# Will this change to a Trainium2 kernel pass its check?

The kernel runs 3 model parts in a row (dcn, ernie, nllbd) on the 8 cores of one Trainium2 chip. It is written with Tile and Bass and kept as a source tree under src/, which a build step joins into one file. The check builds it, runs it in the instruction-level simulator with the race detector on, and compares the outputs with a reference. The source before the change passes.

## The change

~~~diff
--- a/src/common/kit.py
+++ b/src/common/kit.py
@@ -17,7 +17,7 @@
         self.model.bank_of = self.arena.bank_of
         self.flags: set[str] = set()
         self.chain = None
-        self.left: dict[str, float] = {}
+        self.ranks: dict[str, int] = {}
         self.stream, self.pipeline = Stream(self, loads), Pipeline(self)
         self.sb, self.ring = self.arena.sb, self.arena.ring
         self.exchanges: dict[str, float] = {}
@@ -35,7 +35,7 @@
         self.log.append((stage, self.model.now))
         self.stream.pump()
     def stage(self, name: str, groups):
-        self.chain.left = self.left.get(name, self.chain.left)
+        self.chain.rank = self.ranks.get(name, self.chain.rank)
         self.enter(name)
         yield from groups
         self.flags.add(name)
--- a/src/common/weave.py
+++ b/src/common/weave.py
@@ -9,9 +9,8 @@
         except StopIteration as end:
             return end.value
 class Chain:
-    def __init__(self, name: str, groups):
-        self.name, self.groups, self.done, self.group = name, groups, False, None
-        self.left = 0.0
+    def __init__(self, name: str, groups, rank: int):
+        self.name, self.groups, self.rank, self.done, self.group = name, groups, rank, False, None
     def trace(self) -> None:
         self.group = next(self.groups, None)
         self.done = self.group is None
@@ -28,13 +27,13 @@
     for chain in chains:
         trace(chain)
     while any(not c.done for c in chains):
-        waiting = sorted(((c.start(model, kit.flags), -c.left, i) for i, c in enumerate(chains) if not c.done))
-        start, left, i = waiting[0]
+        waiting = sorted(((c.start(model, kit.flags), -c.rank, i) for i, c in enumerate(chains) if not c.done))
+        start, rank, i = waiting[0]
         chain = chains[i]
         assert start < float("inf"), [(c.name, c.group) for c in chains]
         engine, *rest = chain.group
         if engine != AFTER:
-            rivals = [w for w in waiting if w[1] < left and chains[w[2]].group[0] != AFTER]
+            rivals = [w for w in waiting if w[1] < rank and chains[w[2]].group[0] != AFTER]
             for other_start, _, j in sorted(rivals, key=lambda w: w[1]):
                 patience = min(PATIENCE, rest[0]) if chains[j].group[0] == engine else SAME
                 if other_start < start + patience:
--- a/src/plan.py
+++ b/src/plan.py
@@ -6,21 +6,21 @@
 from src.nllbd import plan as nllbd
 LONG = [
     ("dcn.in", 0, 8), ("dcn.c0", 8, 13), ("dcn.d1", 12, 22), ("dcn.d2", 21, 36), ("dcn.c1", 25, 36),
-    ("dcn.d3", 35, 40), ("dcn.c2", 39, 52), ("ernie.norm", 51, 63), ("nllbd.mem", 60, 66), ("ernie.qkv.a", 63, 75),
-    ("ernie.attn.a", 72, 79), ("ernie.o.a", 76, 82), ("ernie.x1.a", 79, 94), ("ernie.up.a", 91, 117),
-    ("ernie.down.a", 114, 123), ("ernie.out.a", 120, 131), ("nllbd.in", 128, 150), ("nllbd.qkv", 147, 152),
-    ("nllbd.attn", 149, 156), ("nllbd.o", 153, 179), ("nllbd.cq", 176, 187), ("nllbd.cattn", 184, 192),
-    ("nllbd.co", 189, 202), ("nllbd.up", 199, 208), ("nllbd.down", 205, 211), ("nllbd.out", 208, 214),
-    ("end", 214, 214),
+    ("dcn.d3", 35, 40), ("dcn.c2", 39, 52), ("ernie.norm", 51, 63), ("nllbd.mem", 60, 66), ("ernie.qkv.a", 63, 79),
+    ("ernie.attn.a", 76, 87), ("ernie.o.a", 84, 92), ("ernie.x1.a", 89, 101), ("ernie.up.a", 98, 125),
+    ("ernie.down.a", 122, 131), ("ernie.out.a", 128, 138), ("nllbd.in", 135, 155), ("nllbd.qkv", 152, 157),
+    ("nllbd.attn", 154, 160), ("nllbd.o", 157, 169), ("nllbd.cq", 166, 174), ("nllbd.cattn", 171, 179),
+    ("nllbd.co", 176, 189), ("nllbd.up", 186, 194), ("nllbd.down", 191, 199), ("nllbd.out", 196, 217),
+    ("end", 204, 217),
 ]
 HEAVY = [
-    ("ernie.attn.e", 74, 88), ("ernie.attn.b", 85, 104), ("ernie.attn.c", 101, 123), ("ernie.x1.b", 120, 146),
-    ("ernie.x1.c", 143, 175), ("ernie.out.b", 172, 197), ("ernie.out.c", 194, 217), ("end.fill", 214, 214),
+    ("ernie.attn.e", 69, 84), ("ernie.attn.b", 81, 116), ("ernie.attn.c", 113, 131), ("ernie.x1.b", 128, 140),
+    ("ernie.x1.c", 137, 183), ("ernie.out.b", 180, 207), ("ernie.out.c", 204, 207), ("end.fill", 204, 217),
 ]
 LIGHT = [
-    ("nllbd.ckv", 83, 84), ("ernie.qkv.e", 63, 77), ("ernie.qkv.b", 74, 97), ("ernie.qkv.c", 94, 104),
-    ("ernie.o.b", 101, 119), ("ernie.o.c", 116, 146), ("ernie.up.b", 143, 169), ("ernie.down.b", 166, 175),
-    ("ernie.up.c", 172, 185), ("ernie.down.c", 182, 214),
+    ("nllbd.ckv", 81, 82), ("ernie.qkv.e", 63, 72), ("ernie.qkv.b", 69, 92), ("ernie.qkv.c", 89, 116),
+    ("ernie.o.b", 113, 131), ("ernie.o.c", 128, 140), ("ernie.up.b", 137, 174), ("ernie.down.b", 171, 183),
+    ("ernie.up.c", 180, 203), ("ernie.down.c", 200, 217),
 ]
 STAGES = [Stage(*s, chain) for chain, stages in enumerate((LONG, HEAVY, LIGHT)) for s in stages]
 FIRST, LAST = "dcn.in", "end"
--- a/src/schedule.py
+++ b/src/schedule.py
@@ -21,13 +21,10 @@
     "ernie.hT.all.a": 8.5, "ernie.osum.in.a": 6.0, "ernie.h2T.all.a": 6.0, "ernie.part.in.a": 5.0,
     "nllbd.in": 5.0, "nllbd.mix.own": 4.5, "nllbd.mix.cross": 4.5, "nllbd.part.in": 4.0,
 }
-LEFT = {
-    "ernie.norm": 200, "nllbd.mem": 90, "ernie.qkv.a": 100, "ernie.attn.a": 99, "ernie.o.a": 98, "ernie.x1.a": 78, "ernie.up.a": 70,
-    "ernie.out.a": 60, "nllbd.in": 56, "nllbd.qkv": 48, "nllbd.attn": 46, "nllbd.o": 38, "nllbd.cq": 33, "nllbd.cattn": 30,
-    "nllbd.co": 22, "nllbd.up": 18, "nllbd.down": 14, "nllbd.out": 7,
-    "ernie.attn.e": 95, "ernie.attn.b": 94, "ernie.attn.c": 85, "ernie.x1.b": 75, "ernie.x1.c": 60, "ernie.out.b": 20, "ernie.out.c": 14,
-    "nllbd.ckv": 40, "ernie.qkv.e": 96, "ernie.qkv.b": 97, "ernie.qkv.c": 90, "ernie.o.b": 84, "ernie.o.c": 72, "ernie.up.b": 54,
-    "ernie.down.b": 44, "ernie.up.c": 38, "ernie.down.c": 30,
+RANKS = {
+    **{f"ernie.{name}": 8 for name in ("attn.e", "attn.b", "attn.c", "x1.b", "x1.c", "out.b", "out.c")},
+    **{f"ernie.{name}": 6 for name in ("qkv.e", "qkv.b", "qkv.c", "o.b", "o.c")},
+    **{name: 3 for name in ("nllbd.ckv", "ernie.up.b", "ernie.down.b", "ernie.up.c", "ernie.down.c")},
 }
 def run(tc, ins, outs) -> None:
     with tc.sbuf_pool(name="sbuf", bufs=1) as sbuf, tc.psum_pool(name="psum", bufs=1) as psum, tc.manual_schedule():
@@ -38,13 +35,11 @@
         with exchange.opened(kit, landings) as kit.net:
             dcn(kit)
             kit.exchanges, kit.outputs = EXCHANGES, make_outputs(kit)
-            kit.left = LEFT
-            weave(kit, [Chain("long", long_chain(kit)), Chain("heavy", heavy_chain(kit)), Chain("light", light_chain(kit))])
+            kit.ranks = RANKS
+            weave(kit, [Chain("long", long_chain(kit), 5), Chain("heavy", heavy_chain(kit), 8), Chain("light", light_chain(kit), 6)])
             kit.enter("end.fill")
-            kit.outputs["out1.c"].send()
-            kit.outputs["out1.c"].own()
+            kit.outputs["out1.c"].finish(fence=True)
             nllbd_leave.finish(kit)
-            kit.outputs["out1.c"].finish(fence=True)
         kit.enter("end")
         print("LOG", kit.model.free[PE], [(n, round(t, 1)) for n, t in kit.log])
 def make_outputs(kit) -> dict:
@@ -155,6 +150,9 @@
     for name in ("out1.e", "out1.b"):
         kit.outputs[name].finish()
     yield from stage("ernie.out.c", ernie_leave.run(kit, low, C))
+    yield POOL, 0.1
+    kit.outputs["out1.c"].send()
+    kit.outputs["out1.c"].own()
 def light_chain(kit):
     ring, stage, landed = kit.ring(3, 3), kit.stage, kit.net.landed
     yield AFTER, "nllbd.mem"
~~~

## Review

The diff replaces the LEFT priorities with RANKS in src/schedule.py, redraws the stage spans in src/plan.py, and moves the send and own of out1.c. This look reads src/schedule.py from line 28 on, with the weave call at line 42. In what order does the long chain yield its stages?

~~~text
$ cat -n src/schedule.py | sed -n '28,107p'
28	    "ernie.attn.e": 95, "ernie.attn.b": 94, "ernie.attn.c": 85, "ernie.x1.b": 75, "ernie.x1.c": 60, "ernie.out.b": 20, "ernie.out.c": 14,
29	    "nllbd.ckv": 40, "ernie.qkv.e": 96, "ernie.qkv.b": 97, "ernie.qkv.c": 90, "ernie.o.b": 84, "ernie.o.c": 72, "ernie.up.b": 54,
30	    "ernie.down.b": 44, "ernie.up.c": 38, "ernie.down.c": 30,
31	}
32	def run(tc, ins, outs) -> None:
33	    with tc.sbuf_pool(name="sbuf", bufs=1) as sbuf, tc.psum_pool(name="psum", bufs=1) as psum, tc.manual_schedule():
34	        kit = Kit(tc, ins, outs, sbuf, psum, plan.STAGES, plan.slots(), plan.loads())
35	        kit.vec = Vectors(kit, plan.GROUPS)
36	        landings = {name: kit.sb(name)[:] for name in plan.LANDINGS}
37	        landings |= {name: outputs.landing(kit, name, *sizes) for name, sizes in OUTPUTS.items()}
38	        with exchange.opened(kit, landings) as kit.net:
39	            dcn(kit)
40	            kit.exchanges, kit.outputs = EXCHANGES, make_outputs(kit)
41	            kit.left = LEFT
42	            weave(kit, [Chain("long", long_chain(kit)), Chain("heavy", heavy_chain(kit)), Chain("light", light_chain(kit))])
43	            kit.enter("end.fill")
44	            kit.outputs["out1.c"].send()
45	            kit.outputs["out1.c"].own()
46	            nllbd_leave.finish(kit)
47	            kit.outputs["out1.c"].finish(fence=True)
48	        kit.enter("end")
49	        print("LOG", kit.model.free[PE], [(n, round(t, 1)) for n, t in kit.log])
50	def make_outputs(kit) -> dict:
51	    y0, ya, yb, yc = (kit.sb(name) for name in ("dcn.y", "ernie.y.a", "ernie.y.b", "ernie.y.c"))
52	    half, out = SHARE // 2, lambda name, *args, **more: outputs.Output(kit, name, *args, **more)
53	    every = [
54	        out("out0", y0[:], 0, 0, blocks=4, pieces=4),
55	        out("out1.a", ya[:], 1, 0, part=(1, 2)),
56	        out("out1.e", yb[:half, :], 1, 0, part=(0, 2)),
57	        out("out1.b", yb[half:, :], 1, 1),
58	        out("out1.c", yc[:], 1, 2),
59	    ]
60	    return {o.name: o for o in every}
61	def dcn(kit) -> None:
62	    consts.make(kit)
63	    dcn_enter.load(kit)
64	    kit.enter("dcn.in")
65	    warm(kit, 38)
66	    turns = kit.ring(2, 4)
67	    dcn_enter.turned(kit, turns, 0)
68	    kit.enter("dcn.c0")
69	    tiles = cross.start(kit, kit.ring(0, 2))
70	    dcn_enter.turned(kit, turns, 1)
71	    dcn_enter.own_channels(kit)
72	    kit.vec.turn("dcn.cols", kit.ring(6, 1))
73	    cross.run(kit, 0, tiles)
74	    kit.enter("dcn.d1")
75	    deep.first(kit, kit.ring(2, 4))
76	    kit.enter("dcn.d2")
77	    sums = deep.start_second(kit, kit.ring(2, 2))
78	    kit.enter("dcn.c1")
79	    cross.run(kit, 1, pairs.banks(kit.ring(0, 2), 4))
80	    deep.second(kit, sums)
81	    kit.enter("dcn.d3")
82	    sums = deep.last(kit, kit.ring(4, 4))
83	    kit.enter("dcn.c2")
84	    tail.cross(kit, kit.ring(0, 4))
85	    tail.norm(kit)
86	    rope.double(kit)
87	    warm(kit, 22)
88	    kit.vec.turn("ernie.cols", kit.ring(3, 1))
89	    kit.model.reset()
90	    tail.finish(kit, sums)
91	def long_chain(kit):
92	    high, stage, landed = kit.ring(6, 2), kit.stage, kit.net.landed
93	    y0, y1a = kit.outputs["out0"], kit.outputs["out1.a"]
94	    kit.hooks = {
95	        "ernie.osum.in.a": [lambda: ernie_enter.gather(kit, 2)],
96	        "ernie.h2T.all.a": [lambda: y0.send(1)],
97	        "nllbd.in": [lambda: y0.send(1)],
98	        "nllbd.mix.own": [lambda: y0.send(2), lambda: y1a.send(1)],
99	    }
100	    yield from stage("ernie.norm", ernie_enter.run(kit, kit.ring(0, 4)))
101	    yield from rope.tables(kit, kit.ring(2, 2))
102	    yield PE, 0.2
103	    kit.vec.turn("nllbd.turned", kit.ring(7, 1))
104	    yield from stage("nllbd.mem", memory.turned(kit, kit.ring(0, 2)))
105	    yield from stage("ernie.qkv.a", qkv.run(kit, high, QUERIES["a"]))
106	    yield from stage("ernie.attn.a", attention.attend(kit, "a", (0,), high, high, high))
107	    yield from stage("ernie.o.a", oproj.run(kit, high, A))
~~~

Lines 91-107 show the long chain taking banks ring(6, 2), with nllbd.mem before ernie.qkv.a. The heavy chain and its waits lie past these lines and were not shown. This look follows the last hunk of src/schedule.py. Which banks and flags do heavy_chain and light_chain take?

~~~text
$ cat -n src/schedule.py | sed -n '108,187p'
108	    yield from stage("ernie.x1.a", oproj.norm(kit, high, A))
109	    yield PE, 0.2
110	    kit.vec.turn("nllbd.norms", high)
111	    yield from stage("ernie.up.a", mlp.up(kit, high, A))
112	    yield from stage("ernie.down.a", mlp.down(kit, high, A))
113	    y0.own()
114	    yield from stage("ernie.out.a", ernie_leave.run(kit, high, A))
115	    yield from stage("nllbd.in", nllbd_enter.send(kit))
116	    yield from nllbd_enter.begin(kit)
117	    yield from narrow.norm(kit, high, kit.sb("nllbd.in"), "a", parts=2)
118	    yield from stage("nllbd.qkv", narrow.qkv(kit, high))
119	    yield from stage("nllbd.attn", attend.own(kit, high))
120	    banks = yield from residual.begin(kit, high, "o")
121	    yield from stage("nllbd.o", residual.run(kit, banks, "o", kit.sb("nllbd.in")))
122	    yield from stage("nllbd.cq", narrow.norm(kit, high, kit.sb("nllbd.x"), "c"))
123	    yield from narrow.cross_q(kit, high)
124	    yield AFTER, "nllbd.ckv"
125	    yield from stage("nllbd.cattn", attend.cross(kit, high))
126	    banks = yield from residual.begin(kit, high, "co")
127	    yield from stage("nllbd.co", residual.run(kit, banks, "co", kit.sb("nllbd.x")))
128	    yield from stage("nllbd.up", narrow.norm(kit, high, kit.sb("nllbd.x"), "m"))
129	    yield from nllbd_mlp.up(kit, high)
130	    yield from stage("nllbd.down", nllbd_mlp.down(kit, high))
131	    y0.finish()
132	    y1a.own()
133	    y1a.finish()
134	    ps = yield from nllbd_leave.begin(kit, high)
135	    yield from stage("nllbd.out", nllbd_leave.run(kit, ps))
136	def heavy_chain(kit):
137	    low, stage, landed = kit.ring(0, 3), kit.stage, kit.net.landed
138	    rings = kit.ring(0, 2), kit.ring(2, 1), kit.ring(2, 1)
139	    yield AFTER, "ernie.qkv.e"
140	    yield from stage("ernie.attn.e", attention.attend(kit, "e", (1,), *rings))
141	    yield AFTER, "ernie.qkv.b"
142	    yield from stage("ernie.attn.b", attention.attend(kit, "b", (2, 3), *rings))
143	    yield AFTER, "ernie.qkv.c"
144	    yield from stage("ernie.attn.c", attention.attend(kit, "c", (4, 5), *rings))
145	    for c in (B, C):
146	        yield from landed(f"ernie.osum.in.{c.name}")
147	        yield from stage(f"ernie.x1.{c.name}", oproj.norm(kit, low, c))
148	    yield from landed("ernie.part.in.b")
149	    yield from stage("ernie.out.b", ernie_leave.run(kit, low, B))
150	    for name in ("out1.e", "out1.b"):
151	        yield POOL, 0.1
152	        kit.outputs[name].send()
153	        kit.outputs[name].own()
154	    yield from landed("ernie.part.in.c")
155	    for name in ("out1.e", "out1.b"):
156	        kit.outputs[name].finish()
157	    yield from stage("ernie.out.c", ernie_leave.run(kit, low, C))
158	def light_chain(kit):
159	    ring, stage, landed = kit.ring(3, 3), kit.stage, kit.net.landed
160	    yield AFTER, "nllbd.mem"
161	    yield from stage("ernie.qkv.e", qkv.run(kit, ring, QUERIES["e"]))
162	    for name in "bc":
163	        yield from landed(f"ernie.hT.all.{name}")
164	        yield from stage(f"ernie.qkv.{name}", qkv.run(kit, ring, QUERIES[name]))
165	        if name == "b":
166	            yield from stage("nllbd.ckv", memory.products(kit, ring))
167	    for c in (B, C):
168	        yield AFTER, f"ernie.attn.{c.name}"
169	        yield from stage(f"ernie.o.{c.name}", oproj.run(kit, ring, c))
170	    for c in (B, C):
171	        yield from landed(f"ernie.h2T.all.{c.name}")
172	        yield from stage(f"ernie.up.{c.name}", mlp.up(kit, ring, c))
173	        yield from stage(f"ernie.down.{c.name}", mlp.down(kit, ring, c))
~~~

Lines 136-144 show heavy_chain waiting for ernie.qkv.e before ernie.attn.e, with no wait there on ernie.qkv.a, which the long chain emits at line 105. The hunk's ranks put qkv.e at 6 and attn.e at 8, while the long chain has 5. Which token ranges do QUERIES a, e, b and c name, and who uses them?

~~~text
$ grep -rnE 'QUERIES|KEYS|\bSPANS\b|\.rank\b|\.left\b' src
src/ernie/config.py:39:QUERIES = {q.name: q for q in (Queries("a", 0, 0, 16, True), Queries("e", 0, 16, 16, False), Queries("b", 1, 0, 32, True), Queries("c", 2, 0, 32, True))}
src/ernie/plan.py:6:from src.ernie.config import A, BLOCKS, C, CHUNKS, HEADS, HIDDEN, MINE, PARTS, QUERIES, TOKENS
src/ernie/plan.py:56:    out = [slot for q in QUERIES.values() for slot in query_slots(q)] + [slot for c in CHUNKS for slot in chunk_slots(c)]
src/schedule.py:14:from src.ernie.config import A, B, C, QUERIES
src/schedule.py:41:            kit.left = LEFT
src/schedule.py:105:    yield from stage("ernie.qkv.a", qkv.run(kit, high, QUERIES["a"]))
src/schedule.py:161:    yield from stage("ernie.qkv.e", qkv.run(kit, ring, QUERIES["e"]))
src/schedule.py:164:        yield from stage(f"ernie.qkv.{name}", qkv.run(kit, ring, QUERIES[name]))
src/dcn/enter.py:7:    nc, pid, pid_act = kit.nc, kit.rank, kit.nc.scalar.partition_id()
src/common/kit.py:20:        self.left: dict[str, float] = {}
src/common/kit.py:26:        self.rank = self.tc.nc.sync.partition_id()
src/common/kit.py:27:        self.parity = self.rank % 2
src/common/kit.py:38:        self.chain.left = self.left.get(name, self.chain.left)
src/common/weave.py:14:        self.left = 0.0
src/common/weave.py:31:        waiting = sorted(((c.start(model, kit.flags), -c.left, i) for i, c in enumerate(chains) if not c.done))
~~~

The previous result placed qkv.run in ernie.qkv.a, qkv.e, qkv.b and qkv.c at src/schedule.py lines 105, 161 and 164. The import from the ernie package makes src/ernie/qkv.py the likely home of it. Which tiles does qkv.run write for a query set, and does set a write keys or values that set e does not?

~~~text
$ cat -n src/ernie/qkv.py | sed -n '1,70p'
1	from src.common.dims import ACT, BF16, CORES, F32, KD, P, SHARE
2	from src.common.mm import busy, in_units, turn
3	from src.common.model import DVE, PE, SCALAR, Emptied
4	from src.ernie import rope
5	from src.ernie.config import HEADS, SCALE
6	def run(kit, ring, q):
7	    nc, wq, v, every = kit.nc, kit.sb("ernie.wq"), kit.sb("ernie.v"), kit.sb(f"ernie.hT.all.{'abc'[q.part]}")
8	    qT, kT, wide = kit.sb("ernie.qT"), kit.sb("ernie.kT"), SHARE * CORES
9	    all_cols = slice(q.part * wide, (q.part + 1) * wide)
10	    def of_keys(k: int):
11	        tokens = every[:, :, k, :]
12	        return tokens.rearrange("p r (e u) -> p e r u", e=2) if q.part == 0 else tokens
13	    def project(weight, rhs, n: int):
14	        ps = ring.next((P, n), F32)
15	        yield from in_units(nc, ps, ps[:], [(weight[:, k, :], rhs(k)) for k in range(KD)], n)
16	        return ps
17	    of_queries = lambda k: every[:, :, k, q.start : q.start + q.share]
18	    heads = [(wq[:, :, m * P : (m + 1) * P], of_queries, q.cols, qT[:, m, q.cols], SCALE) for m in range(HEADS)]
19	    keys = [(kit.sb("ernie.wk")[:], of_keys, all_cols, kT[:, all_cols], 1.0)]
20	    finish = None
21	    for i, (weight, rhs, cols, out, scale) in enumerate(keys * q.keys + heads):
22	        n = cols.stop - cols.start
23	        ps = yield from project(weight, rhs, n)
24	        raw = kit.sb(f"ernie.raw.{q.name}", i)[:, :n]
25	        yield SCALAR, 0.35, ps[:]
26	        nc.scalar.activation(out=raw, in_=ps[:], func=ACT.Copy, scale=scale)
27	        if finish:
28	            yield from finish
29	        yield DVE, 0.4, raw
30	        finish = rope.turn_pairs(kit, ring, raw, out, cols, q.name, 2 * i)
31	    if q.keys:
32	        vT = kit.sb(f"ernie.vT.{q.name}")
33	        ps = yield from project(kit.sb("ernie.wv")[:], of_keys, wide)
34	        yield SCALAR, 0.38, ps[:]
35	        nc.scalar.copy(out=vT[:], in_=ps[:])
36	    yield from finish
37	    if q.keys:
38	        back = ring.next((P, 2, P), BF16)
39	        yield PE, busy(2, P), Emptied(back), vT[:]
40	        for j in range(2):
41	            turn(kit, back[:, j, :], vT[:, j * P : (j + 1) * P], P)
42	        yield DVE, 0.3, back[:]
43	        nc.vector.tensor_copy(out=v[:, 2 * q.part : 2 * q.part + 2, :], in_=back[:])
~~~

Lines 18-43 of src/ernie/qkv.py show that set a writes kT columns and v blocks 0 to 1 because its keys field is true, if the fifth field is keys, while e lacks it. Following the tiles ernie.v and ernie.kT from there: which lines read them, and what slots hold them?

~~~text
$ grep -rnE 'ernie\.(v|kT|qT)\b|class Queries|class Slot|out1\.c|fence|def (attend|start|own|send|finish)\b' src
src/ernie/config.py:29:class Queries:
src/ernie/rope.py:32:    def finish():
src/ernie/plan.py:76:        Slot("ernie.qT", (P, HEADS, TOKENS), BF16, "ernie.qkv.a", attn),
src/ernie/plan.py:77:        Slot("ernie.kT", (P, TOKENS), BF16, "ernie.qkv.a", attn),
src/ernie/plan.py:78:        Slot("ernie.v", (P, BLOCKS, P), BF16, "ernie.qkv.a", attn),
src/ernie/attention.py:8:    nc, width, masks, kT = kit.nc, keys_of(block) * P, kit.sb("masks"), kit.sb("ernie.kT")
src/ernie/attention.py:9:    q = kit.sb("ernie.qT")[:, head, block * P : (block + 1) * P]
src/ernie/attention.py:16:def attend(kit, name: str, blocks, for_scores, for_turns, for_mix):
src/ernie/attention.py:17:    nc, v = kit.nc, kit.sb("ernie.v")
src/ernie/attention.py:22:        yield PE, busy(1, width + P), Emptied(ps), kit.sb("ernie.qT")[:, head, block * P : (block + 1) * P], kit.sb("ernie.kT")[:, :width]
src/ernie/qkv.py:7:    nc, wq, v, every = kit.nc, kit.sb("ernie.wq"), kit.sb("ernie.v"), kit.sb(f"ernie.hT.all.{'abc'[q.part]}")
src/ernie/qkv.py:8:    qT, kT, wide = kit.sb("ernie.qT"), kit.sb("ernie.kT"), SHARE * CORES
src/nllbd/leave.py:23:def finish(kit) -> None:
src/nllbd/leave.py:25:    kit.nc.gpsimd.memset(kit.sb("fence")[:], 0.0)
src/nllbd/enter.py:4:def send(kit):
src/nllbd/attend.py:35:def own(kit, ring):
src/schedule.py:19:OUTPUTS = {"out0": (4, SHARE), "out1.a": (1, SHARE // 2), "out1.e": (1, SHARE // 2), "out1.b": (1, SHARE), "out1.c": (1, SHARE)}
src/schedule.py:44:            kit.outputs["out1.c"].send()
src/schedule.py:45:            kit.outputs["out1.c"].own()
src/schedule.py:47:            kit.outputs["out1.c"].finish(fence=True)
src/schedule.py:58:        out("out1.c", yc[:], 1, 2),
src/dcn/cross.py:10:def start(kit, ring) -> list:
src/dcn/tail.py:35:def finish(kit, sums) -> None:
src/common/outputs.py:13:    def send(self, count: int = 99) -> None:
src/common/outputs.py:20:    def own(self) -> None:
src/common/outputs.py:22:    def finish(self, fence: bool = False) -> None:
src/common/outputs.py:26:        if fence:
src/common/outputs.py:27:            kit.nc.gpsimd.memset(kit.sb("fence")[:], 0.0)
src/common/arena.py:12:class Slot:
src/common/weave.py:18:    def start(self, model, flags: set) -> float:
src/common/consts.py:18:        Slot("fence", (1, 8), F32, first, last),
src/common/exchange.py:28:        return self.kit.nc.gpsimd.tensor_copy(out=self.kit.sb("fence")[:1, :1], in_=some[:1, :1])
~~~

Lines 36-43 of src/ernie/qkv.py place the v write at the end of qkv.a. The diff alters src/common/weave.py, which decides emission between chains. Does Chain.start hold back a group whose operand tile has not been written, or does it see flags and operands in some other way?

~~~text
$ cat -n src/common/weave.py | sed -n '1,60p'
1	from src.common.model import is_ap
2	AFTER = "after"
3	PATIENCE = 0.3
4	SAME = 0.12
5	def straight(groups):
6	    while True:
7	        try:
8	            next(groups)
9	        except StopIteration as end:
10	            return end.value
11	class Chain:
12	    def __init__(self, name: str, groups):
13	        self.name, self.groups, self.done, self.group = name, groups, False, None
14	        self.left = 0.0
15	    def trace(self) -> None:
16	        self.group = next(self.groups, None)
17	        self.done = self.group is None
18	    def start(self, model, flags: set) -> float:
19	        engine, *rest = self.group
20	        if engine == AFTER:
21	            return 0.0 if rest[0] in flags else float("inf")
22	        return max([model.free[engine]] + [model.when_written(x) if is_ap(x) else x.when_free(model) for x in rest[1:]])
23	def weave(kit, chains: list[Chain]) -> None:
24	    model = kit.model
25	    def trace(chain: Chain) -> None:
26	        kit.chain = chain
27	        chain.trace()
28	    for chain in chains:
29	        trace(chain)
30	    while any(not c.done for c in chains):
31	        waiting = sorted(((c.start(model, kit.flags), -c.left, i) for i, c in enumerate(chains) if not c.done))
32	        start, left, i = waiting[0]
33	        chain = chains[i]
34	        assert start < float("inf"), [(c.name, c.group) for c in chains]
35	        engine, *rest = chain.group
36	        if engine != AFTER:
37	            rivals = [w for w in waiting if w[1] < left and chains[w[2]].group[0] != AFTER]
38	            for other_start, _, j in sorted(rivals, key=lambda w: w[1]):
39	                patience = min(PATIENCE, rest[0]) if chains[j].group[0] == engine else SAME
40	                if other_start < start + patience:
41	                    start, chain = other_start, chains[j]
42	                    break
43	            model.now = start
44	        trace(chain)
~~~

Line 22 of src/common/weave.py answers that a group starts by its engine, when_written of operands and when_free of the rest, so only AFTER groups use flags. src/ernie/attention.py lines 8, 17 and 22 name kT and v. Where does attend read v, and does its yielded group list v or the keys of qkv.a as operands?

~~~text
$ cat -n src/ernie/attention.py | sed -n '1,70p'
1	from src.common.dims import BF16, F32, HALF, P, spans
2	from src.common.mm import busy, turn
3	from src.common.model import DVE, PE, SCALAR, Emptied
4	from src.common.softmax import divide, peak, powers
5	from src.ernie.config import HEADS, home, keys_of
6	ONE = slice(0, 1)
7	def scores(kit, ps, head: int, block: int) -> None:
8	    nc, width, masks, kT = kit.nc, keys_of(block) * P, kit.sb("masks"), kit.sb("ernie.kT")
9	    q = kit.sb("ernie.qT")[:, head, block * P : (block + 1) * P]
10	    mask = (masks[:, 0::2, :], masks[:, 1:3, :])[block] if block < 2 else masks[:, 0, :]
11	    masked = slice(width - (2 * P if block < 2 else P), width)
12	    nc.tensor.matmul(ps[:, masked], lhsT=kit.sb("ident")[:], rhs=mask, start=True, stop=False)
13	    nc.tensor.matmul(ps[:, masked], lhsT=q, rhs=kT[:, masked], start=False, stop=True)
14	    for a, n in spans(masked.start, HALF):
15	        nc.tensor.matmul(ps[:, a : a + n], lhsT=q, rhs=kT[:, a : a + n], start=True, stop=True)
16	def attend(kit, name: str, blocks, for_scores, for_turns, for_mix):
17	    nc, v = kit.nc, kit.sb("ernie.v")
18	    tile = lambda part, i: kit.sb(f"ernie.{part}.{name}", i)
19	    def begin(i: int, block: int, head: int):
20	        width = keys_of(block) * P
21	        ps = for_scores.next((P, 1, width), F32)
22	        yield PE, busy(1, width + P), Emptied(ps), kit.sb("ernie.qT")[:, head, block * P : (block + 1) * P], kit.sb("ernie.kT")[:, :width]
23	        scores(kit, ps[:, 0, :], head, block)
24	        probs, stats = tile("p", i)[:, :, :width], tile("sm", i)
25	        yield DVE, 0.07 + width / 960, ps[:]
26	        peak(kit, ps, stats, ONE)
27	        yield SCALAR, 0.3 + width / 1200, stats[:, 0, :]
28	        powers(kit, ps, probs, stats, 0)
29	        return i, block, head, probs
30	    def turned(i: int, block: int, head: int, probs):
31	        yield DVE, 0.5, tile("sm", i)[:, 1, :]
32	        divide(kit, probs, tile("sm", i), ONE)
33	        n = keys_of(block)
34	        back = for_turns.next((P, n, P), BF16)
35	        yield PE, busy(n, P), Emptied(back), probs
36	        for k in range(n):
37	            turn(kit, back[:, k, :], probs[:, 0, k * P : (k + 1) * P], P)
38	        on_dve = head == 1 and block < 2
39	        yield (DVE if on_dve else SCALAR), 0.1 + n * P / 1200, back[:]
40	        copy = nc.vector.tensor_copy if on_dve else nc.scalar.copy
41	        copy(out=tile("pT", block)[:, :n, head, :], in_=back[:])
42	    def mixed(block: int):
43	        pT, n = tile("pT", block), keys_of(block)
44	        chunk, cores, cols = home(block)
45	        ps = for_mix.next((P, HEADS, P), F32)
46	        yield PE, busy(n, 2 * P), Emptied(ps), pT[:, :n, :, :], v[:, :n, :]
47	        for k in range(n):
48	            nc.tensor.matmul(ps[:], lhsT=v[:, k, :], rhs=pT[:, k, :, :], start=k == 0, stop=k == n - 1)
49	        yield DVE, 0.42, ps[:]
50	        out = kit.sb(f"ernie.mix.{chunk.name}")[:, :, cores, cols]
51	        nc.vector.tensor_copy(out=out, in_=ps[:].rearrange("p h (s q) -> p h s q", s=cores.stop - cores.start))
52	    before, to_mix = None, None
53	    units = [(block, head) for block in blocks for head in range(HEADS)]
54	    for i, unit in enumerate([*units, None]):
55	        this = (yield from begin(i, *unit)) if unit else None
56	        if before:
57	            yield from turned(*before)
58	        if to_mix is not None:
59	            yield from mixed(to_mix)
60	        to_mix = before[1] if before and before[2] == HEADS - 1 else None
61	        before = this
62	    yield from mixed(to_mix)
~~~

Lines 22 and 46 of src/ernie/attention.py list kT[:, :width] and v[:, :n] as operands, and the groups of attn.e read both with no flag of ernie.qkv.a. Following when_written from line 22 of src/common/weave.py: where is it defined?

~~~text
$ grep -rnE 'when_written|when_free|float\("inf"\)|def keys_of|def home|keys: bool|\.written\b|unwritten' src
src/ernie/config.py:34:    keys: bool
src/ernie/config.py:40:def keys_of(block: int) -> int:
src/ernie/config.py:42:def home(block: int):
src/common/model.py:19:    def when_free(self, model) -> float:
src/common/model.py:27:        self.written: dict[str, list] = {}
src/common/model.py:47:    def when_written(self, ap) -> float:
src/common/model.py:48:        return self._last(self.written, self._where(ap))
src/common/model.py:56:        self.put(self.written, self._where(ap), time, "")
src/common/model.py:61:            start = max(start, self._last(self.written, place, engine))
src/common/model.py:63:            start = max(start, self._last(self.written, place, engine), self._last(self.read, place, engine))
src/common/model.py:70:            self.put(self.written, place, end, engine)
src/common/weave.py:21:            return 0.0 if rest[0] in flags else float("inf")
src/common/weave.py:22:        return max([model.free[engine]] + [model.when_written(x) if is_ap(x) else x.when_free(model) for x in rest[1:]])
src/common/weave.py:34:        assert start < float("inf"), [(c.name, c.group) for c in chains]
src/common/exchange.py:33:        start = max(model.free[POOL], model.when_written(src))
~~~

The grep gives keys_of at src/ernie/config.py:40 and when_written at src/common/model.py:47, which calls _last on the written table; the value for unwritten bytes was not shown. This look follows that to its body. Does _last raise, return infinity or return a small time for a place with no entry?

~~~text
$ cat -n src/common/model.py | sed -n '14,76p'
14	        n *= size
15	    return n
16	class Emptied:
17	    def __init__(self, tile):
18	        self.tile = tile[:]
19	    def when_free(self, model) -> float:
20	        return model.when_read(self.tile)
21	class Model:
22	    def __init__(self):
23	        self.bank_of: dict[str, int] = {}
24	        self.reset()
25	    def reset(self) -> None:
26	        self.free = dict.fromkeys(ENGINES, 0.0)
27	        self.written: dict[str, list] = {}
28	        self.read: dict[str, list] = {}
29	        self.matmuls = [(-WINDOW, 0.0, 2 * BAR)]
30	        self.now = 0.0
31	    def _where(self, ap) -> tuple[str, int, int]:
32	        name, size, (pitch, _), *dims = ap.tensor.name, size_of(ap.dtype), *ap.ap
33	        if isinstance(ap.offset, int):
34	            lo = ap.offset % pitch if pitch else ap.offset
35	            hi = lo + sum(step * (count - 1) for step, count in dims) + 1
36	        else:
37	            lo, hi = 0, pitch
38	        if name in self.bank_of:
39	            base = self.bank_of[name] * BANK
40	            return "psum", base + lo * size, base + hi * size
41	        return name, lo * size, hi * size
42	    @staticmethod
43	    def _last(table: dict, place, engine: str = "") -> float:
44	        key, lo, hi = place
45	        times = [t + (SYNC if who != engine else 0.0) for a, b, t, who in table.get(key, ()) if a < hi and lo < b]
46	        return max(times, default=0.0)
47	    def when_written(self, ap) -> float:
48	        return self._last(self.written, self._where(ap))
49	    def when_read(self, ap) -> float:
50	        return self._last(self.read, self._where(ap))
51	    def put(self, table: dict, place, time: float, engine: str) -> None:
52	        key, lo, hi = place
53	        rest = [x for x in table.get(key, ()) if not (lo <= x[0] and x[1] <= hi and x[2] <= time)]
54	        table[key] = [*rest, (lo, hi, time, engine)]
55	    def arrives(self, ap, time: float) -> None:
56	        self.put(self.written, self._where(ap), time, "")
57	    def run(self, engine: str, took: float, outs: list, ins: list, columns_: tuple = ()) -> None:
58	        ins, outs = [self._where(x) for x in ins], [self._where(x) for x in outs]
59	        start = self.free[engine]
60	        for place in ins:
61	            start = max(start, self._last(self.written, place, engine))
62	        for place in outs:
63	            start = max(start, self._last(self.written, place, engine), self._last(self.read, place, engine))
64	        if engine == PE:
65	            took = self._matmul(start, took, *columns_)
66	        end = self.free[engine] = start + took
67	        for place in ins:
68	            self.put(self.read, place, end, engine)
69	        for place in outs:
70	            self.put(self.written, place, end, engine)
71	    def work(self, until: float) -> float:
72	        since = until - WINDOW
73	        return sum(n * (min(end, until) - max(start, since)) / (end - start) for start, end, n in self.matmuls if end > since)
74	    def _matmul(self, start: float, passes: float, n: int, rows: int) -> float:
75	        self.matmuls = [m for m in self.matmuls if m[1] > start - WINDOW]
76	        took = passes * max(LEAST, n * (FAST if self.work(start) >= BAR else SLOW))
~~~

Lines 43-48 of src/common/model.py return 0.0 for unwritten bytes, so the model does not hold attn.e back. What remains is emission order. Line 30 of src/ernie/qkv.py hands each key and query projection to rope.turn_pairs, and src/ernie/rope.py holds it. Which engines and how long a wait does each projection add, and which ring banks does it take?

~~~text
$ cat -n src/ernie/rope.py | sed -n '1,60p'
1	from src.common.dims import ALU, F32, P
2	from src.common.mm import accumulate, busy
3	from src.common.model import DVE, PE, SCALAR, Emptied
4	from src.common.stream import Load
5	def load() -> Load:
6	    def part(i: int, name: str):
7	        return lambda tile: tile[:, i, :, :], lambda kit: kit.ins[name].rearrange("(j p) e -> p j e", p=P)
8	    return Load("ernie.cs", (part(0, "ernie_cos"), part(1, "ernie_sin")))
9	def double(kit) -> None:
10	    for b in range(2):
11	        kit.nc.gpsimd.tensor_copy(out=kit.sb("ernie.cs2")[:, :, :, :, b], in_=kit.sb("ernie.cs")[:])
12	def tables(kit, ring):
13	    nc, twice = kit.nc, kit.sb("ernie.cs2")
14	    for i, name in enumerate(("ernie.cosT", "ernie.sinT")):
15	        for first, count in ((0, 2), (2, 4)):
16	            ps = ring.next((P, count, P), F32)
17	            yield PE, busy(count, P), Emptied(ps)
18	            for j in range(count):
19	                accumulate(nc, ps[:, j, :], [(twice[:, i, first + j, :, :].rearrange("p e b -> p (e b)"), kit.sb("ident")[:])])
20	            out, flat = kit.sb(name)[:, first * P : (first + count) * P], ps[:].rearrange("p a b -> p (a b)")
21	            yield DVE, 0.7, ps[:]
22	            if first:
23	                nc.vector.tensor_copy(out=out, in_=flat)
24	            else:
25	                for parity in range(2):
26	                    nc.vector.tensor_copy(out=out[:, (1 - parity) * P : (2 - parity) * P], in_=flat[:, parity::2])
27	def turn_pairs(kit, ring, raw, out, cols, name: str, turn: int):
28	    nc, n = kit.nc, cols.stop - cols.start
29	    a, b = (kit.sb(f"ernie.rope.{name}", turn + i)[:, :n] for i in range(2))
30	    nc.vector.tensor_tensor(out=a, in0=raw, in1=kit.sb("ernie.cosT")[:, cols], op=ALU.mult)
31	    nc.vector.tensor_tensor(out=b, in0=raw, in1=kit.sb("ernie.sinT")[:, cols], op=ALU.mult)
32	    def finish():
33	        ps = ring.next((P, n), F32)
34	        swap = kit.sb("swap")[:].rearrange("p a b -> p (a b)")
35	        yield PE, busy(2, n), Emptied(ps), a, b
36	        accumulate(nc, ps[:], [(kit.sb("ident")[:], a), (swap, b)])
37	        yield SCALAR, 0.35, ps[:]
38	        nc.scalar.copy(out=out, in_=ps[:])
39	    return finish()
~~~

Src/ernie/rope.py lines 33-38 answer that each of these projections adds a PE group and a SCALAR copy, in one bank of the caller's ring. v, written at qkv.py:43, is still after all of these. Should attn.e's mix at attention.py:48 be emitted first, how do Tile or the simulator treat a read of never-written bytes: a build refusal or a run-time fault?

~~~text
$ grep -rnE '[Uu]ninit|[Uu]nwritten|never written|before (it is|being|any) writ|not been written|no writer|read.before.writ' lib/concourse
(library or docs, not printed)
~~~

In lib/concourse, bass_interp_rust.pyi lines 453-465 show the simulator's check raising by default on unwritten bytes; those lines show no build refusal. The diff moves out1.c's send and own into the heavy chain, and its finish, in run, ahead of nllbd_leave.finish. Following src/common/outputs.py lines 13-27: which engines do send, own and finish use, and where is the fence used?

~~~text
$ cat -n src/common/outputs.py | sed -n '1,40p'
1	from concourse import mybir
2	from src.common.dims import BF16, CORES, D, SHARE, WIDE_BLOCK
3	SP = mybir.EngineType.SP
4	def landing(kit, name: str, blocks: int, rows: int):
5	    return kit.nc.dram_tensor(name.replace(".", "_"), [blocks, CORES, rows, D], BF16)[:, :, :, :]
6	class Output:
7	    def __init__(self, kit, name: str, rows, index: int, first: int, blocks: int = 1, part: tuple = (0, 1), pieces: int = 1):
8	        self.kit, self.name, self.rows, self.blocks, self.pieces, self.sent = kit, name, rows, blocks, pieces, 0
9	        start, step = part
10	        self.count = SHARE // step
11	        whole = kit.outs[index][first * WIDE_BLOCK : (first + blocks) * WIDE_BLOCK, :]
12	        self.out = whole.rearrange("(s r q e) d -> s r q e d", s=blocks, r=CORES, e=step)[:, :, :, start, :]
13	    def send(self, count: int = 99) -> None:
14	        land, n = self.kit.net.landings[self.name], self.count // self.pieces
15	        for i in range(self.sent, min(self.sent + count, self.pieces)):
16	            q = slice(i * n, (i + 1) * n)
17	            rows = self.rows[q.start * self.blocks : q.stop * self.blocks, :]
18	            self.kit.net.to_first(self.name, lambda rank: land[:, rank, q, :].rearrange("s q d -> q s d"), rows)
19	            self.sent = i + 1
20	    def own(self) -> None:
21	        self.kit.nc.sync.dma_start(out=self.out[:, 0].rearrange("s q d -> q s d"), in_=self.rows)
22	    def finish(self, fence: bool = False) -> None:
23	        kit, land = self.kit, self.kit.net.landings[self.name]
24	        self.send()
25	        kit.net.end_first(self.name, self.pieces)
26	        if fence:
27	            kit.nc.gpsimd.memset(kit.sb("fence")[:], 0.0)
28	        for arm in kit.tc.SwitchCoreId([SP]):
29	            if arm.logical % CORES == 0:
30	                for s in range(self.blocks):
31	                    kit.nc.sync.dma_start(out=self.out[s, 1:], in_=land[s, 1:])
~~~

Lines 13-31 of src/common/outputs.py show send through the net, own and finish as sync DMAs, and the fence memset after end_first. They do not show the bodies of net.to_first and net.end_first, so this hazard stays open, as does placement under the new spans. Does the check confirm that attn.e reads before qkv.a writes?

## Verdict

1. The change replaces LEFT with RANKS. Before, ernie.qkv.a (100) stood above ernie.qkv.e (96) and ernie.attn.e (95). Now the long chain has 5, qkv.e 6 and attn.e 8.

2. Heavy_chain awaits the flag ernie.qkv.e (schedule.py:139). In config.py:39 set a ends in True and set e in False; keys is likely that field. So qkv.py:19 and 31-43 make set a write kT and v blocks 0 and 1, with v last at line 43.

3. attn.e reads kT (attention.py:13-15) and v (line 48). Its groups list both, yet when_written returns 0.0 for unwritten bytes (model.py:43-48), and weave.py:22 adds no flag. Emission order alone guarded these reads, set by start times and left (weave.py:31-42).

4. The new plan starts attn.e at 69 and attn.a, which follows qkv.a, at 76; the old plan had 74 and 72. So attn.e likely reaches its mix before line 43 is emitted. The exact emission times were not computed.

5. The simulator raises on unwritten bytes, or another tensor's, by default (bass_interp_rust.pyi:462).

6. Open: the exchange semaphores and queue behind the moved out1.c send and the earlier finish; slot placement under the new spans. Both weigh less. Banks: heavy has 0-2, light 3-5, long 6-7 in its ring high (schedule.py:92, 137-138, 159), with banks of 0-3 too at lines 100-104.

7. The read of v weighs most: bad read.

Forecast: bad read.

## The check

~~~text
tile_stack_dcn_ernie_nllbd.py: 43 modules, 1935 lines
E   concourse.bass_interp.WorkerFailure: Worker process crashed during simulation: 1 (exit code 1), 2 (exit code 1), 3 (exit code 1), 4 (exit code 1), 5 (exit code 1), 6 (exit code 1), 7 (exit code 1), 8 (exit code 1)
E   Worker 1 raised RuntimeError: Attempt to read data for sbuf tensor ernie_kT_0_4054 (id: 103) accessed memory that's potentially conflicting with
E     - dcn_cols_0_367 (debug: Some(OpDebugInfo(OpDebugInfoData { op_name: None, tensorizer_id: None, filename: Some("tile_stack_dcn_ernie_nllbd.py"), lineno: Some(111), bass_funcname: Some("common_arena__Arena.sb"), kernel_name: Some("test_tile_stack_dcn_ernie_nllbd:timed_kernel"), 
E    [len(self.mem_ids) = 233]
E   caused by RuntimeError: in instruction I-4106: OpDebugInfo(OpDebugInfoData { op_name: None, tensorizer_id: None, filename: Some("tile_stack_dcn_ernie_nllbd.py"), lineno: Some(228), bass_funcname: Some("common_model__Engine.__getattr__.<locals>.timed"), kernel_name: Some("test_tile_stack_dcn_ernie_nllbd:timed_kernel"), 
E   (The other workers' errors are in this exception's `raised`, and on stderr.)
1 failed
~~~

## Finding the cause

The run named ernie_kT holding bytes of dcn_cols, so a kT read came before the kT write; that agrees with attn.e overtaking qkv.a. A flag wait on ernie.qkv.a would likely start attn.e later; the plan ends qkv.a at 79, inside attn.e's span of 69 to 84. Following Arena.sb in the message to src/common/arena.py: what happens to memory when a stage runs outside its planned span?

~~~text
$ cat -n src/common/arena.py | sed -n '1,80p'
1	from dataclasses import dataclass
2	from src.common.dims import BANK, BANKS, P, size_of
3	ALIGN = 32
4	MARGINS = ((16.0, 20.0), (12.0, 15.0), (8.0, 15.0), (5.0, 12.0), (1.0, 10.0))
5	@dataclass(frozen=True)
6	class Stage:
7	    name: str
8	    start: float
9	    end: float
10	    chain: int = 0
11	@dataclass(frozen=True)
12	class Slot:
13	    name: str
14	    shape: tuple
15	    dtype: object
16	    born: str
17	    dies: str
18	    copies: int = 1
19	    @property
20	    def stride(self) -> int:
21	        n = size_of(self.dtype)
22	        for d in self.shape[1:]:
23	            n *= d
24	        return -(-n // ALIGN) * ALIGN
25	    @property
26	    def nbytes(self) -> int:
27	        return self.stride * self.copies
28	def place(slots: list[Slot], stages: list[Stage], margins=MARGINS[-1]) -> tuple[dict[str, int], int]:
29	    near, far = margins
30	    at = {s.name: (i, s) for i, s in enumerate(stages)}
31	    life = {}
32	    for s in slots:
33	        (a, born), (b, dies) = at[s.born], at[s.dies]
34	        assert s.name not in life and born.start <= dies.end, s.name
35	        life[s.name] = (a, born, b, dies)
36	    def before(x, y) -> bool:
37	        (_, _, end, dies), (start, born, _, _) = x, y
38	        if dies.chain == born.chain:
39	            return end < start and dies.end + near <= born.start
40	        return dies.end + far <= born.start
41	    def apart(x, y) -> bool:
42	        return before(x, y) or before(y, x)
43	    done: list[tuple[int, int, tuple]] = []
44	    offsets = {}
45	    for slot in sorted(slots, key=lambda s: (-s.nbytes, life[s.name][0], life[s.name][2])):
46	        mine = life[slot.name]
47	        busy = sorted((lo, hi) for lo, hi, other in done if not apart(mine, other))
48	        start = 0
49	        for lo, hi in busy:
50	            if start + slot.nbytes <= lo:
51	                break
52	            start = max(start, hi)
53	        offsets[slot.name] = start
54	        done.append((start, start + slot.nbytes, mine))
55	    return offsets, max(hi for _, hi, _ in done)
56	class Ring:
57	    def __init__(self, arena: "Arena", first: int, count: int, more: tuple = ()):
58	        assert first + count <= BANKS
59	        self.arena, self.banks, self.count, self.turn = arena, [*range(first, first + count), *more], count + len(more), 0
60	    def next(self, shape, dtype, name: str = "ps"):
61	        nbytes = size_of(dtype)
62	        for d in shape[1:]:
63	            nbytes *= d
64	        wide = -(-nbytes // BANK)
65	        if self.turn % self.count + wide > self.count:
66	            self.turn = 0
67	        bank = self.banks[self.turn % self.count]
68	        self.turn = (self.turn + wide) % self.count
69	        return self.arena.bank(bank, shape, dtype, name)
70	class Arena:
71	    def __init__(self, sbuf, psum, slots: list[Slot], stages: list[Stage], limit: int):
72	        self.sbuf, self.psum = sbuf, psum
73	        self.slots = {s.name: s for s in slots}
74	        for margins in MARGINS:
75	            self.offsets, self.total = place(slots, stages, margins)
76	            if self.total <= limit:
77	                break
78	        assert self.total <= limit, f"the plan takes {self.total} bytes of a partition, {limit} are there"
79	        self.tiles: dict[tuple[str, int], object] = {}
80	        self.bank_of: dict[str, int] = {}
~~~

The message places the failing instruction at line 228 of the joined kernel, in common_model__Engine, with the tile dcn_cols made in Arena.sb. The calling line is not in the excerpt. Which lines of check.log name the source frames of instruction I-4106, or a LOG line of stage times that shows when ernie.attn.e and ernie.attn.a were entered?

~~~text
$ grep -rnE '^LOG|LOG |I-4106|bass_funcname: Some\("ernie' check.log
18:RuntimeError: in instruction I-4106: OpDebugInfo(OpDebugInfoData { op_name: None, tensorizer_id: None, filename: Some("tile_stack_dcn_ernie_nllbd.py"), lineno: Some(228), bass_funcname: Some("common_model__Engine.__getattr__.<locals>.timed"), kernel_name: Some("test_tile_stack_dcn_
38:RuntimeError: in instruction I-4106: OpDebugInfo(OpDebugInfoData { op_name: None, tensorizer_id: None, filename: Some("tile_stack_dcn_ernie_nllbd.py"), lineno: Some(228), bass_funcname: Some("common_model__Engine.__getattr__.<locals>.timed"), kernel_name: Some("test_tile_stack_dcn_
58:RuntimeError: in instruction I-4106: OpDebugInfo(OpDebugInfoData { op_name: None, tensorizer_id: None, filename: Some("tile_stack_dcn_ernie_nllbd.py"), lineno: Some(228), bass_funcname: Some("common_model__Engine.__getattr__.<locals>.timed"), kernel_name: Some("test_tile_stack_dcn_
78:RuntimeError: in instruction I-4106: OpDebugInfo(OpDebugInfoData { op_name: None, tensorizer_id: None, filename: Some("tile_stack_dcn_ernie_nllbd.py"), lineno: Some(228), bass_funcname: Some("common_model__Engine.__getattr__.<locals>.timed"), kernel_name: Some("test_tile_stack_dcn_
98:RuntimeError: in instruction I-4106: OpDebugInfo(OpDebugInfoData { op_name: None, tensorizer_id: None, filename: Some("tile_stack_dcn_ernie_nllbd.py"), lineno: Some(228), bass_funcname: Some("common_model__Engine.__getattr__.<locals>.timed"), kernel_name: Some("test_tile_stack_dcn_
118:RuntimeError: in instruction I-4106: OpDebugInfo(OpDebugInfoData { op_name: None, tensorizer_id: None, filename: Some("tile_stack_dcn_ernie_nllbd.py"), lineno: Some(228), bass_funcname: Some("common_model__Engine.__getattr__.<locals>.timed"), kernel_name: Some("test_tile_stack_dcn
138:RuntimeError: in instruction I-4106: OpDebugInfo(OpDebugInfoData { op_name: None, tensorizer_id: None, filename: Some("tile_stack_dcn_ernie_nllbd.py"), lineno: Some(228), bass_funcname: Some("common_model__Engine.__getattr__.<locals>.timed"), kernel_name: Some("test_tile_stack_dcn
158:RuntimeError: in instruction I-4106: OpDebugInfo(OpDebugInfoData { op_name: None, tensorizer_id: None, filename: Some("tile_stack_dcn_ernie_nllbd.py"), lineno: Some(228), bass_funcname: Some("common_model__Engine.__getattr__.<locals>.timed"), kernel_name: Some("test_tile_stack_dcn
194:E   caused by RuntimeError: in instruction I-4106: OpDebugInfo(OpDebugInfoData { op_name: None, tensorizer_id: None, filename: Some("tile_stack_dcn_ernie_nllbd.py"), lineno: Some(228), bass_funcname: Some("common_model__Engine.__getattr__.<locals>.timed"), kernel_name: Some("test_
~~~

In arena.py, place lets slots of different chains share bytes when the planned end of one and start of the other lie at least the far margin apart; line 6 of check.log has attn.e entered at 16.9 and attn.a, which follows qkv.a, at 23.6. Arena.sb itself lies past line 80. Does it create a tile on first use and free it by stage, and what guards reuse of its bytes?

~~~text
$ cat -n src/common/arena.py | sed -n '79,125p'
79	        self.tiles: dict[tuple[str, int], object] = {}
80	        self.bank_of: dict[str, int] = {}
81	    def sb(self, name: str, copy: int = 0):
82	        slot = self.slots[name]
83	        copy %= slot.copies
84	        if (name, copy) not in self.tiles:
85	            offset = self.offsets[name] + copy * slot.stride
86	            tile = self.sbuf.tile(list(slot.shape), slot.dtype, offset=offset, name=f"{name.replace('.', '_')}_{copy}")
87	            self.tiles[name, copy] = tile
88	        return self.tiles[name, copy]
89	    def bank(self, bank: int, shape, dtype, name: str):
90	        assert shape[0] <= P
91	        tile = self.psum.tile(list(shape), dtype, offset=bank * BANK, name=name)
92	        self.bank_of[tile[:].tensor.name] = bank
93	        return tile
94	    def ring(self, first: int, count: int, more: tuple = ()) -> Ring:
95	        return Ring(self, first, count, more)
~~~

Arena.sb makes a tile on first use at a fixed planned offset and keeps it; no stage release stands there, nor a check against the planned spans. Line 6 of check.log holds the entered times. When was ernie.attn.b entered, so that a later attn.e can be weighed?

~~~text
$ cat -n check.log | sed -n '5,24p'
5	INFO: forking 8 workers one after another
7	Worker: 1, cores: [0]
8	Worker: 2, cores: [1]
9	Worker: 3, cores: [2]
10	Worker: 4, cores: [3]
11	Worker: 5, cores: [4]
12	Worker: 6, cores: [5]
13	Worker: 7, cores: [6]
14	Worker: 8, cores: [7]
15	INFO: coresim phase fork 8 workers: 0.19s wall, 0.16s cpu in this process
16	INFO: coresim phase copy 0.1 GB of inputs into 8 cores (0.1 GB used in place): 0.03s wall, 0.05s cpu in this process
17	Worker 7 failed:
18	RuntimeError: in instruction I-4106: OpDebugInfo(OpDebugInfoData { op_name: None, tensorizer_id: None, filename: Some("tile_stack_dcn_ernie_nllbd.py"), lineno: Some(228), bass_funcname: Some("common_model__Engine.__getattr__.<locals>.timed"), kernel_name: Some("test_tile_stack_dcn_ernie_nllbd:timed_kernel"), ant_traceback: Some("  File \"test_sim_stack_dcn_ernie_nllbd.py\", line 1161, in test_tile_stack_dcn_ernie_nllbd\n    _rtest()\n  File \"test_sim_stack_dcn_ernie_nllbd.py\", line 867, in test_tile_stack_dcn_ernie_nllbd\n    _ret = tile_stack_dcn_ernie_nllbd_kernel(tc, ins, outs)\n  File \"src/main.py:20, in tile_stack_dcn_ernie_nllbd_kernel\n    schedule__run(tc, ins, outs)\n  File \"src/schedule.py:39, in schedule__run\n    common_weave__weave(kit, [common_weave__Chain(\"long\
~~~

Line 6 of check.log has attn.b entered at 28.7, 11.8 after attn.e at 16.9, and attn.a at 23.6, so a wait to 23.6 leaves 5.1 before attn.b. The listing of line 18 cuts the call stack short. Does the stack of I-4106 pass through line 13 or 15 of src/ernie/attention.py, the reads of kT?

~~~text
$ grep -rnE 'I-4106.*src/schedule.py:140.*src/ernie/attention.py:2[0-9].*src/ernie/attention.py:1[35]' check.log
(nothing)
~~~

No line matched with schedule.py:140, whose number belongs to the source before the change; line 18 has the weave call at src/schedule.py:39, so the numbers have moved. Without that number, does the stack of I-4106 still name src/ernie/attention.py, at line 13 or 15 where kT is read?

~~~text
$ grep -rnE 'I-4106.*src/ernie/attention.py:1[35]' check.log
18:RuntimeError: in instruction I-4106: OpDebugInfo(OpDebugInfoData { op_name: None, tensorizer_id: None, filename: Some("tile_stack_dcn_ernie_nllbd.py"), lineno: Some(228), bass_funcname: Some("common_model__Engine.__getattr__.<locals>.timed"), kernel_name: Some("test_tile_stack_dcn_
38:RuntimeError: in instruction I-4106: OpDebugInfo(OpDebugInfoData { op_name: None, tensorizer_id: None, filename: Some("tile_stack_dcn_ernie_nllbd.py"), lineno: Some(228), bass_funcname: Some("common_model__Engine.__getattr__.<locals>.timed"), kernel_name: Some("test_tile_stack_dcn_
58:RuntimeError: in instruction I-4106: OpDebugInfo(OpDebugInfoData { op_name: None, tensorizer_id: None, filename: Some("tile_stack_dcn_ernie_nllbd.py"), lineno: Some(228), bass_funcname: Some("common_model__Engine.__getattr__.<locals>.timed"), kernel_name: Some("test_tile_stack_dcn_
78:RuntimeError: in instruction I-4106: OpDebugInfo(OpDebugInfoData { op_name: None, tensorizer_id: None, filename: Some("tile_stack_dcn_ernie_nllbd.py"), lineno: Some(228), bass_funcname: Some("common_model__Engine.__getattr__.<locals>.timed"), kernel_name: Some("test_tile_stack_dcn_
98:RuntimeError: in instruction I-4106: OpDebugInfo(OpDebugInfoData { op_name: None, tensorizer_id: None, filename: Some("tile_stack_dcn_ernie_nllbd.py"), lineno: Some(228), bass_funcname: Some("common_model__Engine.__getattr__.<locals>.timed"), kernel_name: Some("test_tile_stack_dcn_
118:RuntimeError: in instruction I-4106: OpDebugInfo(OpDebugInfoData { op_name: None, tensorizer_id: None, filename: Some("tile_stack_dcn_ernie_nllbd.py"), lineno: Some(228), bass_funcname: Some("common_model__Engine.__getattr__.<locals>.timed"), kernel_name: Some("test_tile_stack_dcn
138:RuntimeError: in instruction I-4106: OpDebugInfo(OpDebugInfoData { op_name: None, tensorizer_id: None, filename: Some("tile_stack_dcn_ernie_nllbd.py"), lineno: Some(228), bass_funcname: Some("common_model__Engine.__getattr__.<locals>.timed"), kernel_name: Some("test_tile_stack_dcn
158:RuntimeError: in instruction I-4106: OpDebugInfo(OpDebugInfoData { op_name: None, tensorizer_id: None, filename: Some("tile_stack_dcn_ernie_nllbd.py"), lineno: Some(228), bass_funcname: Some("common_model__Engine.__getattr__.<locals>.timed"), kernel_name: Some("test_tile_stack_dcn
194:E   caused by RuntimeError: in instruction I-4106: OpDebugInfo(OpDebugInfoData { op_name: None, tensorizer_id: None, filename: Some("tile_stack_dcn_ernie_nllbd.py"), lineno: Some(228), bass_funcname: Some("common_model__Engine.__getattr__.<locals>.timed"), kernel_name: Some("test_
~~~

The match at line 18 confirms that I-4106 passes through line 13 or 15 of src/ernie/attention.py, the reads of kT. In that log attn.a was entered at 23.6 and attn.b at 28.7, 5.1 apart. Does a wait on ernie.qkv.a before attn.e let the changed kernel pass?

The message names ernie_kT, read where the bytes were last written through dcn_cols. The stack of I-4106 passes through src/ernie/attention.py line 13 or 15, which read kT. Set a of config.py:39 has keys True and set e has False, so ernie.qkv.a writes the first kT columns and v blocks (qkv.py:19, 43). Before ernie.attn.e the heavy chain awaited the flag ernie.qkv.e alone, and Model._last gives 0.0 for unwritten bytes. LEFT held qkv.a (100) above qkv.e (96) and attn.e (95). The change's Chain("long", long_chain(kit), 5), with qkv.e at 6 and attn.e at 8 in RANKS, reversed this: attn.e was entered at 16.9, and attn.a, which follows qkv.a, at 23.6. The scores were therefore emitted while kT was still unwritten.

~~~diff
--- a/src/schedule.py
+++ b/src/schedule.py
@@ -131,6 +131,7 @@
 def heavy_chain(kit):
     low, stage, landed = kit.ring(0, 3), kit.stage, kit.net.landed
     rings = kit.ring(0, 2), kit.ring(2, 1), kit.ring(2, 1)
+    yield AFTER, "ernie.qkv.a"
     yield AFTER, "ernie.qkv.e"
     yield from stage("ernie.attn.e", attention.attend(kit, "e", (1,), *rings))
     yield AFTER, "ernie.qkv.b"
~~~

The kernel likely passes. The heavy chain starts attn.e after both flags, so kT and v are written first. attn.e should move to about 23.6 or earlier and attn.b by little, so the planned spans likely still hold. The remaining doubt is the unread exchange code behind out1.c.

~~~text
tile_stack_dcn_ernie_nllbd.py: 43 modules, 1936 lines
Relative error of output 0 in the simulator: 3.301e-03
Relative error of output 1 in the simulator: 4.540e-03
Relative error of output 2 in the simulator: 5.549e-03
1 passed
~~~

## Why

In src/schedule.py the heavy chain waited for the flag ernie.qkv.e before ernie.attn.e, though ernie.qkv.a writes the first columns of ernie.kT. LEFT had ranked qkv.a (100) above qkv.e (96) and attn.e (95); the change gave them 5, 6 and 8. Model._last returns 0.0 for unwritten bytes, so kT as an operand did not delay attn.e. The failed run stopped at a kT read in src/ernie/attention.py on bytes last written through dcn_cols; adding only the wait on ernie.qkv.a made the changed kernel pass. The runs do not isolate the ranks from the rest of the change, nor show whether ernie.v would also have been read too early.

In these runs, attn.e read kT safely with qkv.a ranked ahead or with its flag awaited, and failed with neither.

Read before the verdict: src/schedule.py:28-107, src/schedule.py:108-187, src/ernie/qkv.py:1-70, src/common/weave.py:1-60, src/ernie/attention.py:1-70, src/common/model.py:14-76, src/ernie/rope.py:1-60, src/common/outputs.py:1-40.
